# Will this change to a Trainium2 kernel pass its check?

The kernel runs 3 model parts in a row (whispd, granmoe, helium) on the 8 cores of one Trainium2 chip. It is written with Tile and Bass and kept as a source tree under src/, which a build step joins into one file. The check builds it, runs it in the instruction-level simulator with the race detector on, and compares the outputs with a reference. The source before the change passes.

## The change

~~~diff
--- a/src/common/context.py
+++ b/src/common/context.py
@@ -8,19 +8,16 @@
         self.t = arena.place(nc, placings)
         self.ps, self.pb = arena.banks(psum)
         self._sems = {}
-        rank = {e: e.partition_id() for e in (self.pe, self.act)}
-        self.at = SimpleNamespace(
-            act_rows=self.act.snap(rank[self.act] // 4 * 96),
-            pe_half=self.pe.snap(rank[self.pe] // 4 * 768),
-            pe_mask=self.pe.snap(96 - rank[self.pe] // 4 * 96),
-            pe_column=self.pe.snap(rank[self.pe] % 4 * 256),
-        )
     def sem(self, name):
-        if name not in self._sems:
-            self._sems[name] = self.tc.alloc_semaphore(name)
-        return self._sems[name]
-    def remote(self, name):
         if name not in self._sems:
             self._sems[name] = self.tc.alloc_semaphore(name, fresh=True)
         return self._sems[name]
+    def locate(self):
+        pe, act = self.pe.partition_id(), self.act.partition_id()
+        self.at = SimpleNamespace(
+            act_rows=self.act.snap(act // 4 * 96),
+            pe_half=self.pe.snap(pe // 4 * 768),
+            pe_mask=self.pe.snap(96 - pe // 4 * 96),
+            pe_column=self.pe.snap(pe % 4 * 256),
+        )
 
--- a/src/common/exchange.py
+++ b/src/common/exchange.py
@@ -1,21 +1,23 @@
 from src.common import routes
 LANDED = 16
+def meet(k):
+    k.pool.remote_sem_update_broadcast(k.sem("meet"), k.sem("meet.left"), replica_group_size=8)
 def gather(k, name, out, src, pattern, **sizes):
-    return k.pool.remote_dma_broadcast_einops(out, src, k.remote(name), k.sem(name + ".left"), repeat=pattern, sizes=sizes or None)
+    return k.pool.remote_dma_broadcast_einops(out, src, k.sem(name), k.sem(name + ".left"), repeat=pattern, sizes=sizes or None)
 def scatter(k, name, out, src, pattern, **sizes):
-    return k.pool.remote_dma_broadcast_einops(out, src, k.remote(name), k.sem(name + ".left"), rearrange=pattern, sizes=sizes or None)
+    return k.pool.remote_dma_broadcast_einops(out, src, k.sem(name), k.sem(name + ".left"), rearrange=pattern, sizes=sizes or None)
 def within_half(k, name, out_of_group, src):
-    landed, left = k.remote(name), k.sem(name + ".left")
+    landed, left = k.sem(name), k.sem(name + ".left")
     for arm, rank in routes.arms(k):
         for member in range(4):
             routes.send(k, arm, rank // 4 * 4 + member, out_of_group(rank % 4), src, landed, left)
 def across_halves(k, name, out_src):
-    landed, left = k.remote(name), k.sem(name + ".left")
+    landed, left = k.sem(name), k.sem(name + ".left")
     for arm, rank in routes.arms(k):
         for out, src in out_src:
             routes.send(k, arm, rank ^ 4, out, src, landed, left)
 def landed(k, engine, name, count=LANDED):
-    engine.wait_ge(k.remote(name), count)
+    engine.wait_ge(k.sem(name), count)
 def left(k, engine, *sends):
     for name, count in sends:
         engine.wait_ge(k.sem(name + ".left"), count)
--- a/src/common/vectors.py
+++ b/src/common/vectors.py
@@ -1,6 +1,6 @@
-def fetch(k, group, rows):
+def fetch(k, engine, group, rows):
     for out, src in rows:
-        k.act.dma_start(out=out, in_=src).then_inc(k.sem(f"vec.{group}"), 16)
+        engine.dma_start(out=out, in_=src).then_inc(k.sem(f"vec.{group}"), 16)
 def by_partition(vector, chunks):
     return vector.rearrange("(p c) -> p c", c=chunks)
 def as_row(vector):
--- a/src/granmoe/loads.py
+++ b/src/granmoe/loads.py
@@ -2,8 +2,8 @@
 from src.granmoe.config import BLOCKS, EXPERTS
 def vectors(k):
     gain = k.ins["granmoe_g_m"]
-    rows = [Load(f"moe_gain.{s}", k.t.moe_gain_in[:, s : s + n], gain[f : f + 128 * n].rearrange("(p c) -> p c", c=n)) for s, f, n in BLOCKS]
-    return rows + [Load("gates", k.t.gates[:], k.ins["granmoe_gates"][:, :])]
+    rows = [(k.t.moe_gain_in[:, s : s + n], gain[f : f + 128 * n].rearrange("(p c) -> p c", c=n)) for s, f, n in BLOCKS]
+    return rows + [(k.t.gates[:], k.ins["granmoe_gates"][:, :])]
 def weights(k):
     out = []
     for e in range(EXPERTS):
--- a/src/granmoe/tokens.py
+++ b/src/granmoe/tokens.py
@@ -1,18 +1,15 @@
 from src.common import exchange
 from src.common.kinds import ADD, FN, MUL
 from src.common.order import wait
-from src.common.stream import need
 from src.common.transpose import turn
-from src.granmoe.config import BLOCKS, CHUNKS, D, EPS, HEAD, TAIL
+from src.granmoe.config import CHUNKS, D, EPS, HEAD, TAIL
 LO, HI = (0, 6, 1, 7, 2), (3, 4, 5)
 ORDER = (0, 3, 6, 1, 4, 7, 5, 2)
 def ready(k, engine, slot):
     name, done = ("moe.lo", LO) if slot in LO else ("moe.hi", HI)
     wait(k, engine, (name, done.index(slot) + 1))
-def gain(k, index):
-    for s, _, _ in BLOCKS:
-        need(k, k.dve, index, f"moe_gain.{s}")
-    need(k, k.dve, index, "gates")
+def gain(k):
+    wait(k, k.dve, ("vec.granmoe", 64))
     k.dve.tensor_copy(out=k.t.moe_gain[:], in_=k.t.moe_gain_in[:]).then_inc(k.sem("moe.gain"), 1)
 def turned(k):
     t = k.t
--- a/src/helium/attend.py
+++ b/src/helium/attend.py
@@ -41,7 +41,7 @@
     for g in range(2):
         k.dve.tensor_copy(out=t.mix_h[:, E * g : E * g + E], in_=out[32 * g : 32 * g + B, :]).then_inc(k.sem("hel.mixed"), 1)
     wait(k, k.pe, ("hel.mixed", 2))
-    turn(k.pe, [(k.pb[5][0:16, B * j : B * j + B], t.mix_h[:, 16 * j : 16 * j + 16]) for j in range(16)], t.ident).then_inc(k.sem("hel.mt"), 1)
+    turn(k.pe, [(k.pb[5][0:16, B * j : B * j + B], t.mix_h[:, j:256:16]) for j in range(16)], t.ident).then_inc(k.sem("hel.mt"), 1)
     wait(k, k.dve, ("hel.mt", 1))
     k.dve.tensor_copy(out=t.mix_ht[:], in_=k.pb[5][0:16, 0 : 16 * B]).then_inc(k.sem("hel.sent"), 1)
     wait(k, k.pool, ("hel.sent", 1))
--- a/src/helium/cache.py
+++ b/src/helium/cache.py
@@ -9,11 +9,10 @@
     for i, tensor in enumerate((k.t.q_sparse, k.t.p_sparse)):
         wait(k, k.pool, ("cache.zero", i))
         k.pool.memset(tensor[:], 0.0).then_inc(k.sem("cache.zero"), 1)
-def rotation(k, index):
+def rotation(k):
     t, dve, d = k.t, k.dve, k.sem("rot.dve")
     even, odd = slice(0, 127, 2), slice(1, 128, 2)
-    for name in ("hel_gain", "cos.0", "cos.1", "sin.0", "sin.1"):
-        need(k, dve, index, name)
+    wait(k, dve, ("vec.helium", 80))
     dve.tensor_copy(out=t.hel_gain[:], in_=t.hel_gain_in[:]).then_inc(d, 1)
     dve.tensor_reduce(out=t.turn_by[:, 0:1], in_=t.ident[:, even], axis=FREE, op=ADD).then_inc(d, 1)
     dve.tensor_copy(out=t.turn_by[:, 3:4], in_=t.cos_in[:]).then_inc(d, 1)
--- a/src/helium/loads.py
+++ b/src/helium/loads.py
@@ -2,23 +2,22 @@
 READ = (("moe.turned", 2),)
 def vectors(k):
     t = k.t
-    rows = [Load("hel_gain", t.hel_gain_in[:].rearrange("p (h c) -> p h c", h=2), k.ins["helium_g_a"].rearrange("(h p c) -> p h c", h=2, c=8))]
+    rows = [(t.hel_gain_in[:].rearrange("p (h c) -> p h c", h=2), k.ins["helium_g_a"].rearrange("(h p c) -> p h c", h=2, c=8))]
     for out, name in ((t.cos_in, "cos"), (t.sin_in, "sin")):
         src = k.ins["helium_" + name].rearrange("o i -> i o")
-        rows += [Load(f"{name}.{odd}", out[odd:128:2, :], src) for odd in (0, 1)]
+        rows += [(out[odd:128:2, :], src) for odd in (0, 1)]
     return rows
 def weights(k):
     t = k.t
     wqkv = t.wqkv[:].rearrange("p (h c) n -> p h c n", h=2)
     proj = lambda name: k.ins["helium_w_" + name].rearrange("(h p c) n -> p h c n", h=2, c=8)
     cache = lambda name: k.ins[f"helium_{name}_past"].rearrange("b o s e -> s (b o) e")
-    out = [Load("k_cache", t.k_cache[:], cache("k"), READ)]
+    out = []
     for name, lo, hi in (("q", 0, 256), ("k", 256, 384), ("v", 384, 512)):
         for h in range(2):
             out.append(Load(f"w{name}_h.{h}", wqkv[:, h, :, lo:hi], proj(name)[:, h], READ))
+    out.append(Load("k_cache", t.k_cache[:], cache("k"), READ))
     out.append(Load("v_cache", t.v_cache[:], cache("v"), READ))
-    for r in range(8):
-        src = k.ins["helium_w_o"][256 * r : 256 * r + 256, :].rearrange("(j e) n -> e j n", e=16)
-        out.append(Load(f"woh.{r}", t.woh[16 * r : 16 * r + 16], src, READ))
+    out.append(Load("woh", t.woh[:], k.ins["helium_w_o"].rearrange("(p j) n -> p j n", j=16), READ))
     return out
 
--- a/src/helium/output.py
+++ b/src/helium/output.py
@@ -11,8 +11,7 @@
     chain(k.pe, k.ps[6][0:B, 0:256], pairs, opens=True)
 def emit(k, index):
     t = k.t
-    for r in range(8):
-        need(k, k.pe, index, f"woh.{r}")
+    need(k, k.pe, index, "woh")
     exchange.landed(k, k.pe, "mix_h")
     chain(k.pe, k.ps[6][0:B, 0:256], [(t.mix_hall[:, j, :], t.woh[:, j, :]) for j in range(16)]).then_inc(k.sem("hel.y"), 1)
     wait(k, k.dve, ("hel.y", 1))
--- a/src/schedule.py
+++ b/src/schedule.py
@@ -8,21 +8,32 @@
 from src.helium import tokens as helium_tokens
 from src.whispd import cross_attn, cross_kv, cross_q, handover, loads, mlp, norms, out_proj, qkv, self_attn
 def emit(k):
-    every = loads.weights(k) + granmoe_loads.vectors(k) + helium_loads.vectors(k) + granmoe_loads.weights(k) + helium_loads.weights(k)
+    every = loads.weights(k) + granmoe_loads.weights(k) + helium_loads.weights(k)
     index = {load.name: i for i, load in enumerate(every)}
-    tables.logs(k)
-    vectors.fetch(k, "first", loads.first(k))
-    consts.emit(k)
-    stream.issue(k, every, 0)
+    enter(k, every)
     whispd(k, index)
     granmoe(k, index)
     helium(k, index)
     settle(k)
+def enter(k, every):
+    vectors.fetch(k, k.act, "gain", loads.group(k, "gain"))
+    stream.issue(k, every[:1], 0)
+    vectors.fetch(k, k.sp, "qkv", loads.group(k, "qkv"))
+    stream.issue(k, every[1:], 1)
+    tables.logs(k)
+    k.locate()
+    consts.emit(k)
+    exchange.meet(k)
+    for name in ("kv", "cross", "mlp"):
+        vectors.fetch(k, k.pool, name, loads.group(k, name))
+    vectors.fetch(k, k.pool, "granmoe", granmoe_loads.vectors(k))
+    vectors.fetch(k, k.pool, "helium", helium_loads.vectors(k))
 def whispd(k, index):
     t = k.t
     k.pe.wait_ge(k.sem("consts.pool"), 1)
-    warm.spin(k, 30)
+    warm.spin(k, 24)
     qkv.seed(k)
+    warm.spin(k, 8)
     norms.enter(k, index)
     qkv.emit(k, index)
     cross_kv.turned(k, 0, index)
@@ -31,33 +42,38 @@
     self_attn.shift(k)
     cross_kv.project(k, 0, index)
     self_attn.mix(k)
+    cross_kv.copies(k, 0)
     cross_kv.turned(k, 1, index)
     self_attn.turned(k)
     out_proj.gather(k, "heads", t.mix_t, t.mix_all, ("self.dve", 5))
     out_proj.seed_x(k, index)
-    cross_kv.project(k, 1, index)
-    cross_kv.turned(k, 2, index)
-    cross_kv.project(k, 2, index)
+    for i in (1, 2):
+        cross_kv.project(k, i, index)
+        cross_kv.copies(k, i)
+        cross_kv.turned(k, i + 1, index)
     cross_kv.piece(k, 0)
-    norms.other_gains(k, index)
-    cross_kv.turned(k, 3, index)
+    norms.other_gains(k)
     out_proj.project(k, "heads", index, "wo", t.mix_all)
+    cross_q.seed(k)
     cross_kv.project(k, 3, index)
     norms.before_cross(k)
-    cross_q.seed(k, index)
+    cross_kv.copies(k, 3)
     cross_kv.turned(k, 4, index)
     cross_kv.project(k, 4, index)
     cross_q.emit(k, index)
+    cross_kv.copies(k, 4)
     cross_kv.turned(k, 5, index)
     cross_kv.project(k, 5, index)
+    cross_kv.copies(k, 5)
     cross_kv.piece(k, 1)
-    out_proj.seed_bias(k, index)
+    out_proj.seed_bias(k)
     cross_attn.emit(k)
     cross_attn.finish(k)
     out_proj.gather(k, "heads2", t.mix_t2, t.mix_all2, ("cross.mix_t", 1))
+    mlp.seed(k)
+    warm.spin(k, 24, bank=3)
     consts.emit_folds(k)
     out_proj.project(k, "heads2", index, "wco", t.mix_all2)
-    mlp.seed(k, index)
     norms.before_mlp(k)
     tables.gelu(k)
     mlp.up(k, index)
@@ -66,19 +82,17 @@
     mlp.down(k, index)
     handover.emit(k)
 def granmoe(k, index):
-    granmoe_tokens.gain(k, index)
-    cache.rotation(k, index)
+    granmoe_tokens.gain(k)
+    cache.rotation(k)
     cache.zeros(k)
     granmoe_tokens.turned(k)
     granmoe_tokens.factor(k)
     tables.silu(k)
     granmoe_tokens.eighth(k)
-    experts.emit(k, index, between=lambda e: [fold.chunk(k, c, index) for c in range(3 * e - 6, min(3 * e - 3, 8)) if e >= 2])
+    experts.emit(k, index, between=lambda e: [fold.chunk(k, c, index) for c in range(4 * e - 4, 4 * e) if e < 3])
     combine.part(k)
 def helium(k, index):
     tables.logs(k)
-    for c in range(6, 8):
-        fold.chunk(k, c, index)
     for n in range(3):
         cache.keys(k, n, index)
     helium_tokens.emit(k)
@@ -93,7 +107,8 @@
     output.emit(k, index)
 def settle(k):
     once = ("kv.in0", "kv.in1", "slices", "y0", "tok_a", "tok_b", "y1_in", "y1", "mix_h", "y2")
-    exchange.left(k, k.pool, ("heads", 64), ("heads2", 64), *((name, 16) for name in once[:-1]))
+    exchange.landed(k, k.pool, "meet")
+    exchange.left(k, k.pool, ("meet", 16), ("heads", 64), ("heads2", 64), *((name, 16) for name in once[:-1]))
     exchange.landed(k, k.pool, "y1")
     exchange.left(k, k.pool, (once[-1], 16))
     exchange.landed(k, k.pool, "y2")
--- a/src/whispd/cross_attn.py
+++ b/src/whispd/cross_attn.py
@@ -69,7 +69,7 @@
     mixed = k.ps[6][0:ROWS, 0 : HEADS * WIDE].rearrange("q (h e) -> q h e", h=HEADS)
     softmax.divide(k.dve, t.mixed[:].rearrange("q (h e) -> q h e", h=HEADS), mixed, t.inverse[:], k.sem("cross.div"), 0)
     wait(k, k.pe, ("cross.div", 2))
-    turn(k.pe, [(k.pb[2][0:32, j * 96 : j * 96 + 96], t.mixed[:, 32 * j : 32 * j + 32]) for j in range(6)], t.ident).then_inc(k.sem("cross.turned"), 1)
+    turn(k.pe, [(k.pb[2][0:32, j * 96 : j * 96 + 96], t.mixed[:, j:192:6]) for j in range(6)], t.ident).then_inc(k.sem("cross.turned"), 1)
     wait(k, k.dve, ("cross.turned", 1))
     k.dve.tensor_copy(out=t.mix_t2[:], in_=k.pb[2][0:32, 0:576]).then_inc(k.sem("cross.mix_t"), 1)
 
--- a/src/whispd/cross_kv.py
+++ b/src/whispd/cross_kv.py
@@ -18,7 +18,7 @@
     if i == 0:
         need(k, k.pe, index, "wck")
         need(k, k.pe, index, "wcv")
-        wait(k, k.pe, ("qkv.dve", 2))
+        wait(k, k.pe, ("qkv.dve", 2), ("vec.kv", 48))
     wait(k, k.pe, ("kv.out", 3 * i))
     for n, (out, cols) in enumerate(pair_and_third(ps, 128)):
         row(k.pe, out, t.rows[0:1, B_CK + cols.start : B_CK + cols.stop], t.ones[0:1, 0:128], opens=n == 0)
@@ -27,8 +27,9 @@
     for out, cols in pair_and_third(ps, 128):
         chain(k.pe, out, [(t.wck[:, c, cols], mem_t[:, c, :]) for c in range(6)])
     chain(k.pe, ps[:, 256:448], [(mem_t[:, c, :], t.wcv[:, c, :]) for c in range(6)]).then_inc(k.sem("kv.pe"), 1)
+def copies(k, i):
+    t, ps, out = k.t, k.ps[5], k.sem("kv.out")
     wait(k, k.dve, ("kv.pe", i + 1))
-    out = k.sem("kv.out")
     k.dve.tensor_copy(out=t.keys_c[0:E, i, 0:3:2, :], in_=ps[0:E, 0:256].rearrange("e (h r) -> e h r", h=2)).then_inc(out, 1)
     k.dve.tensor_copy(out=t.keys_c[0:E, i, 1, :], in_=ps[E : 2 * E, 0:128]).then_inc(out, 1)
     k.dve.tensor_copy(out=t.values_c[:, i, :, 0:E], in_=ps[:, 256:448].rearrange("r (h e) -> r h e", h=HEADS)).then_inc(out, 1)
--- a/src/whispd/cross_q.py
+++ b/src/whispd/cross_q.py
@@ -1,10 +1,11 @@
 from src.common.matmul import chain, row
+from src.common.order import wait
 from src.common.prenorm import ORDER, ready
 from src.common.stream import need
 from src.whispd.config import B_CQ, E
 from src.whispd.qkv import pair_and_third
-def seed(k, index):
-    need(k, k.pe, index, "b_cq")
+def seed(k):
+    wait(k, k.pe, ("vec.cross", 48))
     for i, (out, cols) in enumerate(pair_and_third(k.ps[4], 96)):
         row(k.pe, out, k.t.rows[0:1, B_CQ + cols.start : B_CQ + cols.stop], k.t.ones[0:1, 0:96], opens=i == 0)
 def emit(k, index):
--- a/src/whispd/loads.py
+++ b/src/whispd/loads.py
@@ -8,15 +8,17 @@
     if name in GAINS:
         return k.t.gains_in[:, GAINS[name] : GAINS[name] + 6], by_partition(src[:], 6)
     return k.t.rows[0:1, ROWS[name] : ROWS[name] + src.shape[0]], as_row(src[:])
-def first(k):
-    return [vector(k, name) for name in ("g_a", "b_a", "b_q", "b_k", "b_v", "b_ck", "b_cv", "b_o")]
-def _vectors(k, *names):
-    return [Load(name, *vector(k, name)) for name in names]
-def _heads(k, dst, name):
-    return [Load(dst, getattr(k.t, dst)[:], k.ins["whispd_" + name].rearrange("(p c) n -> p c n", c=6))]
-def _out(k, dst, name):
-    w, src = getattr(k.t, dst), k.ins["whispd_" + name]
-    return [Load(f"{dst}.{g}", w[32 * g : 32 * g + 32], src[192 * g : 192 * g + 192, :].rearrange("(j e) n -> e j n", e=32)) for g in range(4)]
+GROUPS = {
+    "gain": ("g_a", "b_a"),
+    "qkv": ("b_q", "b_k", "b_v"),
+    "kv": ("b_ck", "b_cv", "b_o"),
+    "cross": ("g_c", "b_c", "b_cq"),
+    "mlp": ("b_co", "g_m", "b_m", "b_up", "b_down"),
+}
+def group(k, name):
+    return [vector(k, v) for v in GROUPS[name]]
+def _heads(k, dst, name, after=()):
+    return [Load(dst, getattr(k.t, dst)[:], k.ins["whispd_" + name].rearrange("(p c) n -> p c n", c=6), after)]
 def weights(k):
     mem = k.ins["whispd_mem"].rearrange("(i p) d -> p i d", p=128)
     return [
@@ -28,12 +30,10 @@
         *_heads(k, "wck", "w_ck"),
         *_heads(k, "wcv", "w_cv"),
         Load("mem.1", k.t.mem[:, 3:6, :], mem[:, 3:6, :]),
-        *_out(k, "wo", "w_o"),
-        *_vectors(k, "g_c", "b_c", "b_cq"),
+        *_heads(k, "wo", "w_o"),
         *_heads(k, "wcq", "w_cq"),
-        *_out(k, "wco", "w_co"),
-        *_vectors(k, "b_co", "g_m", "b_m", "b_up", "b_down"),
-        Load("wup", k.t.wup[:], k.ins["whispd_w_up"].rearrange("(p c) n -> p c n", c=6)),
+        *_heads(k, "wco", "w_co", (("heads", 64),)),
+        *_heads(k, "wup", "w_up", (("kv.in1", 16),)),
         Load("wdown", k.t.wdown[:], k.ins["whispd_w_down"].rearrange("(m p) n -> p m n", p=128)),
     ]
 
--- a/src/whispd/mlp.py
+++ b/src/whispd/mlp.py
@@ -6,10 +6,8 @@
 from src.common.stream import need
 from src.whispd.config import B_DOWN, B_UP, ROWS
 from src.whispd.out_proj import HALVES
-def seed(k, index):
+def seed(k):
     t = k.t
-    need(k, k.pe, index, "b_up")
-    need(k, k.pe, index, "b_down")
     for m in range(6):
         row(k.pe, _hidden(k, m), t.rows[0:1, B_UP + 128 * m : B_UP + 128 * m + 128], t.ones[0:1, 0:96], opens=m % 3 == 0)
     for bank, lo, hi in HALVES:
--- a/src/whispd/norms.py
+++ b/src/whispd/norms.py
@@ -1,4 +1,5 @@
 from src.common import prenorm
+from src.common.order import wait
 from src.common.stream import need
 from src.whispd import config as c
 from src.whispd.out_proj import residual
@@ -10,15 +11,14 @@
     tiles = [[(t.x[:, i, lo : lo + 384], lo, []) for lo in (0, 384)] for i in range(2)]
     prenorm.statistics(k, "ln_a", tiles)
     prenorm.normalize(k, "ln_a", tiles)
-    k.dve.wait_ge(k.sem("vec.first"), 128)
+    k.dve.wait_ge(k.sem("vec.gain"), 32)
     k.dve.tensor_copy(out=t.gains[:, 0:12], in_=t.gains_in[:, 0:12]).then_inc(k.sem("gains.dve"), 1)
     k.dve.wait_ge(k.sem("gains.dve"), 1)
     k.act.wait_ge(k.sem("gains.dve"), 1)
     ready = [[("ln_a.dve", 8 + 2 * i), ("consts.pool", 1)] for i in range(2)]
     prenorm.transposed(k, "ln_a", 2, _of(k, c.GAIN_A), _of(k, c.BIAS_A), 2, t.h_t, ready)
-def other_gains(k, index):
-    for name in ("g_c", "b_c", "g_m", "b_m"):
-        need(k, k.dve, index, name)
+def other_gains(k):
+    wait(k, k.dve, ("vec.cross", 48), ("vec.mlp", 80))
     k.dve.tensor_copy(out=k.t.gains[:, 12:36], in_=k.t.gains_in[:, 12:36]).then_inc(k.sem("gains.dve"), 1)
     k.dve.wait_ge(k.sem("gains.dve"), 2)
     k.act.wait_ge(k.sem("gains.dve"), 2)
--- a/src/whispd/out_proj.py
+++ b/src/whispd/out_proj.py
@@ -7,14 +7,14 @@
 HALVES = ((0, 0, 512), (1, 512, 768))
 def seed_x(k, index):
     need(k, k.pe, index, "x")
+    wait(k, k.pe, ("vec.kv", 48))
     x = k.t.x[:].rearrange("q p d -> q (p d)")
     for bank, lo, hi in HALVES:
         out = k.ps[bank][0:ROWS, 0 : hi - lo]
         chain(k.pe, out, [(k.t.ident[0:ROWS, 0:ROWS], x[:, ds(k.at.pe_half + lo, hi - lo)])], opens=True)
         row(k.pe, out, k.t.ones[0:1, 0:96], k.t.rows[0:1, B_O + lo : B_O + hi])
-def seed_bias(k, index):
-    need(k, k.pe, index, "b_co")
-    wait(k, k.pe, ("ln_c.dve", 5), ("ln_c.act", 3))
+def seed_bias(k):
+    wait(k, k.pe, ("vec.mlp", 80), ("ln_c.dve", 5), ("ln_c.act", 3))
     for bank, lo, hi in HALVES:
         row(k.pe, k.ps[bank][0:ROWS, 0 : hi - lo], k.t.ones[0:1, 0:96], k.t.rows[0:1, B_CO + lo : B_CO + hi])
 def gather(k, name, src, out, after):
@@ -22,8 +22,7 @@
     exchange.within_half(k, name, lambda g: out[32 * g : 32 * g + 32].rearrange("p j q -> p (j q)"), src[:])
 def project(k, name, index, weights, mixed):
     w = getattr(k.t, weights)
-    for g in range(4):
-        need(k, k.pe, index, f"{weights}.{g}")
+    need(k, k.pe, index, weights)
     exchange.landed(k, k.pe, name, 4 * 16)
     for bank, lo, hi in HALVES:
         chain(k.pe, k.ps[bank][0:ROWS, 0 : hi - lo], [(mixed[:, j, :], w[:, j, lo:hi]) for j in range(6)]).then_inc(k.sem(name + ".pe"), 1)
--- a/src/whispd/qkv.py
+++ b/src/whispd/qkv.py
@@ -8,7 +8,7 @@
     return ((bank[:, 0:n], slice(0, 2 * E)), (bank[0:E, n : 2 * n], slice(2 * E, 3 * E)))
 def seed(k):
     t, ps = k.t, k.ps
-    wait(k, k.pe, ("vec.first", 128), ("consts.dve", 2))
+    wait(k, k.pe, ("vec.qkv", 48), ("consts.dve", 2))
     for bank, first in ((4, B_Q), (5, B_K)):
         for i, (out, cols) in enumerate(pair_and_third(ps[bank], 192)):
             row(k.pe, out, t.rows[0:1, first + cols.start : first + cols.stop], t.ones[0:1, 0:192], opens=i == 0)
--- a/src/whispd/self_attn.py
+++ b/src/whispd/self_attn.py
@@ -58,7 +58,7 @@
 def turned(k):
     t, done = k.t, k.sem("self.pe")
     wait(k, k.pe, ("self.dve", 4))
-    turn(k.pe, [(k.pb[2][0:32, j * 96 : j * 96 + 96], t.mixed[:, 32 * j : 32 * j + 32]) for j in range(6)], t.ident).then_inc(done, 1)
+    turn(k.pe, [(k.pb[2][0:32, j * 96 : j * 96 + 96], t.mixed[:, j:192:6]) for j in range(6)], t.ident).then_inc(done, 1)
     k.dve.wait_ge(done, 7)
     k.dve.tensor_copy(out=t.mix_t[:], in_=k.pb[2][0:32, 0:576]).then_inc(k.sem("self.dve"), 1)
 
~~~

## Review

The diff replaces many load waits with group semaphores, adds two warm.spin calls, one of them with bank=3, and moves the copies of cross_kv. Which files hold the placements, the warm helper, the stream helper and the order helper that the diff calls?

~~~text
$ wc -l src/*
    1 src/NAME
  206 src/build.py
   35 src/common/arena.py
   36 src/common/consts.py
   25 src/common/context.py
   21 src/common/exchange.py
   15 src/common/kinds.py
    9 src/common/matmul.py
    3 src/common/order.py
   15 src/common/plan.py
   58 src/common/prenorm.py
   12 src/common/routes.py
   14 src/common/softmax.py
   16 src/common/stream.py
    6 src/common/tables.py
    6 src/common/transpose.py
    7 src/common/vectors.py
    3 src/common/warm.py
   28 src/granmoe/combine.py
   10 src/granmoe/config.py
   59 src/granmoe/experts.py
   15 src/granmoe/loads.py
   33 src/granmoe/plan.py
   61 src/granmoe/tokens.py
   48 src/helium/attend.py
   35 src/helium/cache.py
   11 src/helium/config.py
   16 src/helium/fold.py
   23 src/helium/loads.py
   21 src/helium/output.py
   45 src/helium/plan.py
   31 src/helium/qkv.py
   26 src/helium/tokens.py
   23 src/main.py
   99 src/schedule.py
   13 src/whispd/config.py
   74 src/whispd/cross_attn.py
   42 src/whispd/cross_kv.py
   21 src/whispd/cross_q.py
   18 src/whispd/handover.py
   38 src/whispd/loads.py
   47 src/whispd/mlp.py
   28 src/whispd/norms.py
   31 src/whispd/out_proj.py
   59 src/whispd/plan.py
   44 src/whispd/qkv.py
   63 src/whispd/self_attn.py
 1550 total
~~~

The list names src/common/warm.py, arena.py, stream.py, order.py, and the plans. The diff adds warm.spin(k, 8) after qkv.seed and warm.spin(k, 24, bank=3) before the heads2 projection. What does warm.py write by default and under bank=3, and which lines of src/ use PSUM banks 2, 3, 6, 7 or computed ones?

~~~text
$ grep -rnE 'warm|spin|bank=|p[sb]\[[23679a-z]|p[sb]\[.*for|self\.p[sb]|def (spin|banks)|in range\(n|k\.p[sb]$' src
src/schedule.py:1:from src.common import consts, exchange, stream, tables, vectors, warm
src/schedule.py:24:    warm.spin(k, 30)
src/common/warm.py:1:def spin(k, count, bank=7):
src/common/warm.py:3:        k.pe.matmul(k.ps[bank][:, 0:128], lhsT=k.t.ident[:], rhs=k.t.ident[:], start=True, stop=True, skip_group_check=True)
src/common/arena.py:26:def banks(psum):
src/common/context.py:9:        self.ps, self.pb = arena.banks(psum)
src/common/prenorm.py:40:            dst = k.pb[bank + part]
src/common/prenorm.py:46:        src = k.pb[bank][:, c * rows : (c + 1) * rows]
src/common/prenorm.py:50:        src = k.pb[bank + 1][:, (c - 3) * rows : (c - 2) * rows]
src/whispd/cross_attn.py:13:    bank = k.ps[2 + r % RING]
src/whispd/cross_attn.py:51:        last = chain(k.pe, k.ps[6][0:ROWS, h * WIDE : h * WIDE + WIDE], [(t.probs_c[:, h, i, :], t.values_c[:, i, h, :])], opens=h == 0 and i == 0)
src/whispd/cross_attn.py:69:    mixed = k.ps[6][0:ROWS, 0 : HEADS * WIDE].rearrange("q (h e) -> q h e", h=HEADS)
src/whispd/cross_attn.py:72:    turn(k.pe, [(k.pb[2][0:32, j * 96 : j * 96 + 96], t.mixed[:, 32 * j : 32 * j + 32]) for j in range(6)], t.ident).then_inc(k.sem("cross.turned"), 1)
src/whispd/cross_attn.py:74:    k.dve.tensor_copy(out=t.mix_t2[:], in_=k.pb[2][0:32, 0:576]).then_inc(k.sem("cross.mix_t"), 1)
src/whispd/cross_kv.py:13:    turn(k.pe, [(k.pb[7][:, c * 128 : c * 128 + 128], t.mem[:, i, c:768:6]) for c in range(6)], t.ident).then_inc(k.sem("kv.turned"), 1)
src/whispd/cross_kv.py:15:    k.act.copy(out=t.mem_t[:, i % 2], in_=k.pb[7][:, 0:768].rearrange("p (c r) -> p c r", c=6)).then_inc(k.sem("kv.mem_t"), 1)
src/whispd/cross_kv.py:29:    chain(k.pe, ps[:, 256:448], [(mem_t[:, c, :], t.wcv[:, c, :]) for c in range(6)]).then_inc(k.sem("kv.pe"), 1)
src/whispd/handover.py:12:        chain(k.pe, k.ps[2 + bank][0:24, 0 : hi - lo], [(t.fold24[:], t.slices[:, lo:hi])], opens=True).then_inc(k.sem("hand.pe"), 1)
src/whispd/handover.py:14:    k.act.copy(out=t.own[:, 0:512], in_=k.ps[2][0:24, :]).then_inc(k.sem("hand.act"), 1)
src/whispd/handover.py:16:    k.dve.tensor_copy(out=t.own[:, 512:768], in_=k.ps[3][0:24, 0:256]).then_inc(k.sem("hand.dve"), 1)
src/whispd/mlp.py:16:        row(k.pe, k.ps[6 + bank][0:ROWS, 0 : hi - lo], t.quarter[0:1, 0:96], t.rows[0:1, B_DOWN + lo : B_DOWN + hi], opens=True)
src/whispd/mlp.py:36:        k.act.mul(k.t.quarter_x[:, lo:hi], k.ps[bank][0:ROWS, 0 : hi - lo], 0.25).then_inc(k.sem("mlp.quarter"), 1)
src/whispd/mlp.py:43:            last = chain(k.pe, k.ps[6 + bank][0:ROWS, 0 : hi - lo], [(t.hid_t[:, m, :], t.wdown[:, m, lo:hi])])
src/whispd/mlp.py:47:        k.dve.tensor_tensor(out=t.part[:, lo:hi], in0=k.ps[6 + bank][0:ROWS, 0 : hi - lo], in1=t.quarter_x[:, lo:hi], op=ADD).then_inc(k.sem("mlp.part"), 1)
src/whispd/self_attn.py:15:        chain(pe, ps[bank][0:ROWS, 0 : n * 192].rearrange("q (h r) -> q h r", h=n), [(ident, wide)], opens=True)
src/whispd/self_attn.py:17:            last = chain(pe, ps[bank][0:ROWS, i * 192 : i * 192 + 192], [(t.queries[0:E, h, :], t.keys[0:E, h, :])])
src/whispd/self_attn.py:23:    softmax.negated_max(k.dve, t.neg[:, 0:2], ps[2][0:ROWS, 0:384].rearrange("q (h r) -> q h r", h=2)).then_inc(dve, 1)
src/whispd/self_attn.py:25:    softmax.negated_max(k.dve, t.neg[:, 2:3], ps[3][0:ROWS, 0:192]).then_inc(dve, 1)
src/whispd/self_attn.py:28:        last = softmax.max_row(pe, ps[6][E : E + 1, h * 96 : h * 96 + 96], t.neg[:, h : h + 1], t.ident)
src/whispd/self_attn.py:31:    k.act.copy(out=t.queries[E : E + 1], in_=ps[6][E : E + 1, 0:288].rearrange("e (h q) -> e h q", h=3)).then_inc(k.sem("self.act"), 1)
src/whispd/self_attn.py:38:        chain(pe, ps[bank][0:ROWS, 0:288].rearrange("r (h q) -> r h q", h=3), [(t.ident[0:ROWS, 0:ROWS], hidden)], opens=True)
src/whispd/self_attn.py:42:            last = chain(pe, ps[bank][0:ROWS, h * 96 : h * 96 + 96], [(t.keys[:, h, j * 96 : j * 96 + 96], t.queries[:, h, :])])
src/whispd/self_attn.py:45:        softmax.weights(k.act, t.probs[:, j, :], ps[bank][0:ROWS, 0:288], SCALE).then_inc(k.sem("self.act"), 1)
src/whispd/self_attn.py:53:            last = chain(pe, ps[6][0:ROWS, h * WIDE : h * WIDE + WIDE], [(t.probs[:, j, h * 96 : h * 96 + 96], t.values[:, j, h, :])], opens=j == 0 and h == 0)
src/whispd/self_attn.py:56:    mixed = ps[6][0:ROWS, 0 : HEADS * WIDE].rearrange("q (h e) -> q h e", h=HEADS)
src/whispd/self_attn.py:61:    turn(k.pe, [(k.pb[2][0:32, j * 96 : j * 96 + 96], t.mixed[:, 32 * j : 32 * j + 32]) for j in range(6)], t.ident).then_inc(done, 1)
src/whispd/self_attn.py:63:    k.dve.tensor_copy(out=t.mix_t[:], in_=k.pb[2][0:32, 0:576]).then_inc(k.sem("self.dve"), 1)
src/whispd/out_proj.py:12:        out = k.ps[bank][0:ROWS, 0 : hi - lo]
src/whispd/out_proj.py:19:        row(k.pe, k.ps[bank][0:ROWS, 0 : hi - lo], k.t.ones[0:1, 0:96], k.t.rows[0:1, B_CO + lo : B_CO + hi])
src/whispd/out_proj.py:29:        chain(k.pe, k.ps[bank][0:ROWS, 0 : hi - lo], [(mixed[:, j, :], w[:, j, lo:hi]) for j in range(6)]).then_inc(k.sem(name + ".pe"), 1)
(77 lines in all)
~~~

warm.py line 3 writes columns 0 to 127 of the chosen bank with start=True and no wait of its own; mlp.seed is now ahead of the spin on bank 3, and mlp.py line 16 seeds bank 6 and its neighbour. Which banks does _hidden in mlp.py pick, and what waits guard mlp.seed?

~~~text
$ cat -n src/whispd/mlp.py | sed -n '1,47p'
1	from src.common import exchange
2	from src.common.kinds import ADD, FN
3	from src.common.matmul import chain, row
4	from src.common.order import wait
5	from src.common.prenorm import ORDER, ready
6	from src.common.stream import need
7	from src.whispd.config import B_DOWN, B_UP, ROWS
8	from src.whispd.out_proj import HALVES
9	def seed(k, index):
10	    t = k.t
11	    need(k, k.pe, index, "b_up")
12	    need(k, k.pe, index, "b_down")
13	    for m in range(6):
14	        row(k.pe, _hidden(k, m), t.rows[0:1, B_UP + 128 * m : B_UP + 128 * m + 128], t.ones[0:1, 0:96], opens=m % 3 == 0)
15	    for bank, lo, hi in HALVES:
16	        row(k.pe, k.ps[6 + bank][0:ROWS, 0 : hi - lo], t.quarter[0:1, 0:96], t.rows[0:1, B_DOWN + lo : B_DOWN + hi], opens=True)
17	def _hidden(k, m):
18	    return k.ps[4 + m // 3][:, m % 3 * 96 : m % 3 * 96 + 96]
19	def up(k, index):
20	    t = k.t
21	    need(k, k.pe, index, "wup")
22	    for m in range(6):
23	        for c in ORDER:
24	            if m == 0:
25	                ready(k, k.pe, "ln_m", c)
26	            last = chain(k.pe, _hidden(k, m), [(t.wup[:, c, 128 * m : 128 * m + 128], t.h_t[:, c, 0:96])])
27	        if m % 3 == 2:
28	            last.then_inc(k.sem("mlp.up"), 1)
29	    exchange.left(k, k.act, ("kv.in0", 16), ("kv.in1", 16))
30	    for i in range(2):
31	        wait(k, k.act, ("mlp.up", i + 1))
32	        k.act.activation(out=t.hid_t[:, 3 * i : 3 * i + 3, :], in_=k.ps[4 + i][:, 0:288].rearrange("f (m q) -> f m q", m=3), func=FN.Gelu_apprx_tanh).then_inc(k.sem("mlp.act"), 1)
33	def quarter(k):
34	    wait(k, k.act, ("ln_m.dve", 5), ("ln_m.act", 3))
35	    for bank, lo, hi in HALVES:
36	        k.act.mul(k.t.quarter_x[:, lo:hi], k.ps[bank][0:ROWS, 0 : hi - lo], 0.25).then_inc(k.sem("mlp.quarter"), 1)
37	def down(k, index):
38	    t = k.t
39	    need(k, k.pe, index, "wdown")
40	    for bank, lo, hi in HALVES:
41	        for m in range(6):
42	            wait(k, k.pe, ("mlp.act", m // 3 + 1))
43	            last = chain(k.pe, k.ps[6 + bank][0:ROWS, 0 : hi - lo], [(t.hid_t[:, m, :], t.wdown[:, m, lo:hi])])
44	        last.then_inc(k.sem("mlp.down"), 1)
45	    for bank, lo, hi in HALVES:
46	        wait(k, k.dve, ("mlp.down", bank + 1), ("mlp.quarter", bank + 1))
47	        k.dve.tensor_tensor(out=t.part[:, lo:hi], in0=k.ps[6 + bank][0:ROWS, 0 : hi - lo], in1=t.quarter_x[:, lo:hi], op=ADD).then_inc(k.sem("mlp.part"), 1)
~~~

The earlier grep on banks showed cross_attn.py line 13 taking a bank 2 + r % RING and lines 69 to 74 reading banks 6 and 2. What do those banks hold when cross_attn.finish ends, and which waits of PE and the readers order them before mlp.seed and the spin on bank 3?

~~~text
$ cat -n src/whispd/cross_attn.py | sed -n '1,74p'
1	from concourse import mybir
2	from src.common import exchange, softmax
3	from src.common.kinds import FREE
4	from src.common.matmul import chain
5	from src.common.order import wait
6	from src.common.transpose import turn
7	from src.whispd.config import E, HEADS, ROWS, SCALE, TILES, WIDE
8	ROUNDS = 3
9	RING = 3
10	SHIFTED = (5, 7)
11	def scores(k, r):
12	    t, (h, j) = k.t, divmod(r, ROUNDS)
13	    bank = k.ps[2 + r % RING]
14	    if r == 0:
15	        wait(k, k.pe, ("cq.act", 2), ("kv.out", 18))
16	    if r in (1, 2):
17	        exchange.landed(k, k.pe, f"kv.in{r - 1}", 16)
18	    if r >= RING:
19	        before, step = divmod(r - RING, ROUNDS)
20	        wait(k, k.pe, ("cross.max", 4 * before + step + 1))
21	    chain(k.pe, bank[0:ROWS, :].rearrange("q (i r) -> q i r", i=4), [(t.queries_c[0:E, h, :], t.keys_c[0:E, 4 * j : 4 * j + 4, h, :])], opens=True).then_inc(k.sem("cross.s"), 1)
22	    k.dve.wait_ge(k.sem("cross.s"), r + 1)
23	    softmax.negated_max(k.dve, t.neg9[:, r : r + 1], bank[0:ROWS, :]).then_inc(k.sem("cross.max"), 1)
24	    if j == ROUNDS - 1:
25	        k.dve.wait_ge(k.sem("cross.max"), 4 * h + 3)
26	        k.dve.tensor_reduce(out=t.neg[:, h : h + 1], in_=t.neg9[:, 3 * h : 3 * h + 3], axis=FREE, op=mybir.AluOpType.min).then_inc(k.sem("cross.max"), 1)
27	def max_row(k, h):
28	    t = k.t
29	    wait(k, k.pe, ("cross.max", 4 * h + 4), ("cross.exp", max(ROUNDS * h - 1, 0)), ("kv.mem_t", 6))
30	    src = k.ps[SHIFTED[ROUNDS * h % 2]][E : E + 1, h * 96 : h * 96 + 96]
31	    softmax.max_row(k.pe, src, t.neg[:, h : h + 1], t.ident).then_inc(k.sem("cross.r"), 1)
32	    k.act.wait_ge(k.sem("cross.r"), h + 1)
33	    k.act.copy(out=t.queries_c[E : E + 1, h, :], in_=src).then_inc(k.sem("cross.row"), 1)
34	def shifted(k, h, j):
35	    t, u = k.t, ROUNDS * h + j
36	    bank = k.ps[SHIFTED[u % 2]]
37	    if u >= 2:
38	        wait(k, k.pe, ("cross.exp", u - 1))
39	    wait(k, k.pe, ("cross.row", h + 1))
40	    for i in range(4):
41	        last = k.pe.matmul(bank[:, i * 96 : i * 96 + 96], lhsT=t.keys_c[:, 4 * j + i, h, :], rhs=t.queries_c[:, h, :], start=i == 0, stop=True, skip_group_check=True)
42	    last.then_inc(k.sem("cross.st"), 1)
43	    k.act.wait_ge(k.sem("cross.st"), u + 1)
44	    out = t.probs_c[:, h, 4 * j : 4 * j + 4, :]
45	    softmax.weights(k.act, out, bank[:, 0:384].rearrange("r (i q) -> r i q", i=4), SCALE).then_inc(k.sem("cross.exp"), 1)
46	def mix(k, h):
47	    t = k.t
48	    for i in range(TILES):
49	        if i % 4 == 0:
50	            wait(k, k.pe, ("cross.exp", ROUNDS * h + i // 4 + 1))
51	        last = chain(k.pe, k.ps[6][0:ROWS, h * WIDE : h * WIDE + WIDE], [(t.probs_c[:, h, i, :], t.values_c[:, i, h, :])], opens=h == 0 and i == 0)
52	    if h == HEADS - 1:
53	        last.then_inc(k.sem("cross.pv"), 1)
54	def emit(k):
55	    for r in range(6):
56	        scores(k, r)
57	    for h in range(HEADS):
58	        max_row(k, h)
59	        for j in range(ROUNDS):
60	            shifted(k, h, j)
61	            if h == 0 and j > 0:
62	                scores(k, 5 + j)
63	        mix(k, h)
64	        if h == 0:
65	            scores(k, 8)
66	def finish(k):
67	    t = k.t
68	    wait(k, k.dve, ("cross.pv", 1))
69	    mixed = k.ps[6][0:ROWS, 0 : HEADS * WIDE].rearrange("q (h e) -> q h e", h=HEADS)
70	    softmax.divide(k.dve, t.mixed[:].rearrange("q (h e) -> q h e", h=HEADS), mixed, t.inverse[:], k.sem("cross.div"), 0)
71	    wait(k, k.pe, ("cross.div", 2))
72	    turn(k.pe, [(k.pb[2][0:32, j * 96 : j * 96 + 96], t.mixed[:, 32 * j : 32 * j + 32]) for j in range(6)], t.ident).then_inc(k.sem("cross.turned"), 1)
73	    wait(k, k.dve, ("cross.turned", 1))
74	    k.dve.tensor_copy(out=t.mix_t2[:], in_=k.pb[2][0:32, 0:576]).then_inc(k.sem("cross.mix_t"), 1)
~~~

mlp.py line 18 places _hidden in banks 4 and 5, so the bank 3 spin does not touch it; cross_attn.py lines 14 to 50 show the cross.max and cross.exp waits, and line 71 the cross.div wait. The diff also moves fold chunks to experts with e below 3, whose range for e=0 is negative. For which e does experts.py call between, and on what do its PE waits depend?

~~~text
$ cat -n src/granmoe/experts.py | sed -n '1,59p'
1	from src.common import exchange
2	from src.common.kinds import FN, MUL
3	from src.common.matmul import chain
4	from src.common.order import wait
5	from src.common.stream import need
6	from src.common.transpose import turn
7	from src.granmoe import tokens
8	from src.granmoe.config import BLOCKS, EXPERTS
9	def products(k, e, slots, index):
10	    t, ring, order = k.t, e % 2, tokens.ORDER
11	    begun = {max(s for s, _, _ in BLOCKS if s <= slot) for slot in order[: order.index(slots[0])]}
12	    for slot in slots:
13	        if e == 0:
14	            tokens.ready(k, k.pe, slot)
15	        first = max(s for s, _, _ in BLOCKS if s <= slot)
16	        for w, bank, done, used in (("wg", 4, "moe.g", "moe.silu"), ("wu", 6, "moe.u", "moe.hid")):
17	            if slot == order[0] and e >= 2:
18	                wait(k, k.pe, (used, e - 1))
19	            if first not in begun:
20	                need(k, k.pe, index, f"{w}{e}.{first}")
21	            last = k.pe.matmul(k.ps[bank + ring][:, :], lhsT=t.h_m[:, slot, :], rhs=getattr(t, f"{w}{e}")[:, slot, :], start=slot == order[0], stop=slot == order[-1], skip_group_check=True)
22	            if slot == order[-1]:
23	                last.then_inc(k.sem(done), 1)
24	        begun.add(first)
25	def hidden(k, e):
26	    t, ring = k.t, e % 2
27	    wait(k, k.act, ("moe.g", e + 1), ("moe.hid", max(e - 1, 0)), ("moe.rs", 2))
28	    k.act.activation(out=t.silu[:, ring, :], in_=k.ps[4 + ring][:, :], func=FN.Silu, scale=t.moe_rstd[:, 0:1]).then_inc(k.sem("moe.silu"), 1)
29	    wait(k, k.dve, ("moe.u", e + 1), ("moe.silu", e + 1), ("moe.t", max(e - 1, 0)), ("moe.gated", 1))
30	    k.dve.scalar_tensor_tensor(out=t.hidden[:, ring, :], in0=k.ps[6 + ring][:, :], scalar=t.gated[:, e : e + 1], in1=t.silu[:, ring, :], op0=MUL, op1=MUL).then_inc(k.sem("moe.hid"), 1)
31	def turned(k, e):
32	    t, ring = k.t, e % 2
33	    wait(k, k.pe, ("moe.hid", e + 1), ("moe.hid_t", max(e - 1, 0)))
34	    turn(k.pe, [(k.pb[2 + ring][:, 128 * c : 128 * c + 128], t.hidden[:, ring, c:512:4]) for c in range(4)], t.ident).then_inc(k.sem("moe.t"), 1)
35	    wait(k, k.dve, ("moe.t", e + 1))
36	    if e == 0:
37	        exchange.left(k, k.dve, ("slices", 16), ("y0", 16), ("heads", 64), ("heads2", 64))
38	    k.dve.tensor_copy(out=t.hidden_t[:, ring], in_=k.pb[2 + ring][:, 0:512].rearrange("f (c t) -> f c t", c=4)).then_inc(k.sem("moe.hid_t"), 1)
39	def down(k, e, index):
40	    t = k.t
41	    need(k, k.pe, index, f"wd{e}")
42	    wait(k, k.pe, ("moe.hid_t", e + 1))
43	    for n in (0, 1):
44	        last = chain(k.pe, k.ps[n][:, :], [(t.hidden_t[:, e % 2, c, :], getattr(t, f"wd{e}")[:, c, 512 * n : 512 * n + 512]) for c in range(4)], opens=e == 0)
45	        if e == EXPERTS - 1:
46	            last.then_inc(k.sem("moe.y"), 1)
47	def emit(k, index, between):
48	    order = tokens.ORDER
49	    products(k, 0, order, index)
50	    hidden(k, 0)
51	    for e in range(1, EXPERTS):
52	        products(k, e, order[:5], index)
53	        turned(k, e - 1)
54	        products(k, e, order[5:], index)
55	        hidden(k, e)
56	        between(e)
57	        down(k, e - 1, index)
58	    turned(k, EXPERTS - 1)
59	    down(k, EXPERTS - 1, index)
~~~

The diff turns every chunk of fold into work for early experts and reorders the Loads in helium/loads.py. Which Loads with which after waits stand in the queue, which lines of src/ need them, and how does stream.issue use their numbers?

~~~text
$ grep -rnE '^def (issue|need|chunk)|enumerate\(loads|Load\(f?"?(e|w|k|v)|after|stream\.|"load|fold.*(bank|ps\[)|READ|need\(k, k\.pe, index, (f"|"w[qkv])|load\.|wqkv|QUEUE|namedtuple|BLOCKS =' src
src/schedule.py:12:    index = {load.name: i for i, load in enumerate(every)}
src/schedule.py:16:    stream.issue(k, every, 0)
src/common/stream.py:3:    def __init__(self, name, dst, src, after=()):
src/common/stream.py:4:        self.name, self.dst, self.src, self.after = name, dst, src, after
src/common/stream.py:6:    return k.sem(f"stream.{i % RING}")
src/common/stream.py:7:def issue(k, loads, first):
src/common/stream.py:8:    for i, load in enumerate(loads, first):
src/common/stream.py:9:        for name, count in load.after:
src/common/stream.py:13:        k.sp.dma_start(out=load.dst, in_=load.src).then_inc(slot(k, i), 16)
src/common/stream.py:14:def need(k, engine, index, name):
src/whispd/cross_kv.py:11:    need(k, k.pe, index, f"mem.{i // PIECE}")
src/whispd/out_proj.py:20:def gather(k, name, src, out, after):
src/whispd/out_proj.py:21:    wait(k, k.pool, after)
src/whispd/out_proj.py:26:        need(k, k.pe, index, f"{weights}.{g}")
src/whispd/loads.py:36:        Load("wup", k.t.wup[:], k.ins["whispd_w_up"].rearrange("(p c) n -> p c n", c=6)),
src/whispd/loads.py:37:        Load("wdown", k.t.wdown[:], k.ins["whispd_w_down"].rearrange("(m p) n -> p m n", p=128)),
src/granmoe/experts.py:20:                need(k, k.pe, index, f"{w}{e}.{first}")
src/granmoe/experts.py:41:    need(k, k.pe, index, f"wd{e}")
src/granmoe/config.py:4:BLOCKS = ((0, 0, 2), (2, 256, 4), (6, 768, 2))
src/granmoe/loads.py:14:        out.append(Load(f"wd{e}", getattr(k.t, f"wd{e}")[:], k.ins["granmoe_w_down"][e].rearrange("(p c) n -> p c n", c=4)))
src/helium/output.py:15:        need(k, k.pe, index, f"woh.{r}")
src/helium/plan.py:6:    ("wqkv", [128, 16, 512], BF16),
src/helium/fold.py:5:def chunk(k, c, index):
src/helium/fold.py:14:    k.act.activation(out=t.second[:], in_=t.wqkv[:, CHUNKS + c, :], func=FN.Copy, scale=t.hel_gain[:, CHUNKS + c : CHUNKS + c + 1]).then_inc(k.sem("fold.act"), 1)
src/helium/fold.py:16:    k.dve.scalar_tensor_tensor(out=t.wqkv[:, c, :], in0=t.wqkv[:, c, :], scalar=t.hel_gain[:, c : c + 1], in1=t.second[:], op0=MUL, op1=ADD).then_inc(k.sem("fold.dve"), 1)
src/helium/loads.py:2:READ = (("moe.turned", 2),)
src/helium/loads.py:12:    wqkv = t.wqkv[:].rearrange("p (h c) n -> p h c n", h=2)
src/helium/loads.py:15:    out = [Load("k_cache", t.k_cache[:], cache("k"), READ)]
src/helium/loads.py:18:            out.append(Load(f"w{name}_h.{h}", wqkv[:, h, :, lo:hi], proj(name)[:, h], READ))
src/helium/loads.py:19:    out.append(Load("v_cache", t.v_cache[:], cache("v"), READ))
src/helium/loads.py:22:        out.append(Load(f"woh.{r}", t.woh[16 * r : 16 * r + 16], src, READ))
src/helium/qkv.py:11:        last = pe.matmul(k.ps[4][0:B, :], lhsT=t.h_h[:, c, :], rhs=t.wqkv[:, c, :], start=c == 0, stop=c == CHUNKS - 1, skip_group_check=True)
~~~

experts.py lines 51 to 56 call between from e=1, so the negative range is never used; the Load lines showed no after for wd, and the other granmoe Loads were not shown. Pool now writes gates, moe_gain_in, hel_gain_in, cos_in and sin_in early. Where are these and gains_in, rows, wup and wco placed, and with which RING does slot wait?

~~~text
$ grep -rnE 'RING|wait_ge\(slot|^    \("(moe_gain_in|gates|hel_gain_in|cos_in|sin_in|gains_in|rows|wup|wco|wo|wdown|ident|mem|mem_t|quarter|fold24|w[gud][0-9])"|"(moe_gain_in|gates|hel_gain_in|cos_in|sin_in|gains_in|rows|wup|wco)"' src
src/schedule.py:59:    out_proj.project(k, "heads2", index, "wco", t.mix_all2)
src/common/stream.py:1:RING = 10
src/common/stream.py:6:    return k.sem(f"stream.{i % RING}")
src/common/stream.py:11:        if i >= RING:
src/common/stream.py:12:            k.sp.wait_ge(slot(k, i), 16 * (i // RING))
src/common/stream.py:16:    engine.wait_ge(slot(k, i), 16 * (i // RING + 1))
src/common/plan.py:4:    ("ident", [128, 128], BF16),
src/common/plan.py:6:    ("quarter", [1, 96], BF16),
src/common/plan.py:9:    ("fold24", [96, 24], BF16),
src/whispd/cross_attn.py:9:RING = 3
src/whispd/cross_attn.py:13:    bank = k.ps[2 + r % RING]
src/whispd/cross_attn.py:18:    if r >= RING:
src/whispd/cross_attn.py:19:        before, step = divmod(r - RING, ROUNDS)
src/whispd/mlp.py:21:    need(k, k.pe, index, "wup")
src/whispd/plan.py:8:    ("mem", [128, 6, 768], BF16),
src/whispd/plan.py:11:    ("wo", [128, 6, 768], BF16),
src/whispd/plan.py:13:    ("wco", [128, 6, 768], BF16),
src/whispd/plan.py:14:    ("wup", [128, 6, 768], BF16),
src/whispd/plan.py:15:    ("wdown", [128, 6, 768], BF16),
src/whispd/plan.py:18:    ("rows", [1, 4224], BF16),
src/whispd/plan.py:19:    ("gains_in", [128, 36], BF16),
src/whispd/plan.py:43:    ("mem_t", [128, 2, 6, 128], BF16),
src/whispd/loads.py:34:        *_out(k, "wco", "w_co"),
src/whispd/loads.py:36:        Load("wup", k.t.wup[:], k.ins["whispd_w_up"].rearrange("(p c) n -> p c n", c=6)),
src/granmoe/tokens.py:15:    need(k, k.dve, index, "gates")
src/granmoe/plan.py:6:    ("moe_gain_in", [128, 8], BF16),
src/granmoe/plan.py:8:    ("gates", [128, 4], BF16),
src/granmoe/loads.py:6:    return rows + [Load("gates", k.t.gates[:], k.ins["granmoe_gates"][:, :])]
src/helium/plan.py:22:    ("hel_gain_in", [128, 16], BF16),
src/helium/plan.py:24:    ("cos_in", [128, 1], BF16),
src/helium/plan.py:25:    ("sin_in", [128, 1], BF16),
~~~

The same diff gives wup a wait on kv.in1 and wco one on heads, which suggests shared bytes in the plan that grep listed as src/whispd/plan.py. Which tiles lie where, and over which others?

~~~text
$ cat -n src/whispd/plan.py | sed -n '1,59p'
1	from src.common import plan as shared
2	from src.common.arena import lay
3	from src.common.kinds import BF16, F32
4	STREAM, _ = lay("stream", 0, [
5	    ("wq", [128, 6, 192], BF16),
6	    ("wk", [128, 6, 192], BF16),
7	    ("wv", [128, 6, 192], BF16),
8	    ("mem", [128, 6, 768], BF16),
9	    ("wck", [128, 6, 192], BF16),
10	    ("wcv", [128, 6, 192], BF16),
11	    ("wo", [128, 6, 768], BF16),
12	    ("wcq", [128, 6, 192], BF16),
13	    ("wco", [128, 6, 768], BF16),
14	    ("wup", [128, 6, 768], BF16),
15	    ("wdown", [128, 6, 768], BF16),
16	])
17	CONSTS, CONSTS_END = lay("consts", shared.END, [
18	    ("rows", [1, 4224], BF16),
19	    ("gains_in", [128, 36], BF16),
20	    ("gains", [128, 36], F32),
21	])
22	STATE, STATE_END = lay("state", 0, [
23	    ("x", [96, 2, 768], BF16),
24	    ("xn", [96, 2, 768], BF16),
25	    ("h_t", [128, 6, 192], BF16),
26	    ("ln_stats", [96, 2, 2, 6], F32),
27	    ("ln_mean", [96, 2, 2], F32),
28	    ("ln_rstd", [96, 2], F32),
29	    ("ln_shift", [96, 1], F32),
30	    ("neg", [96, 3], BF16),
31	    ("neg9", [96, 9], F32),
32	    ("inverse", [96, 3], F32),
33	    ("queries", [65, 3, 96], BF16),
34	    ("keys", [65, 3, 192], BF16),
35	    ("values", [96, 2, 3, 65], BF16),
36	    ("probs", [96, 2, 288], BF16),
37	    ("mixed", [96, 192], BF16),
38	    ("mix_t", [32, 576], BF16),
39	    ("mix_all", [128, 6, 96], BF16),
40	    ("queries_c", [65, 3, 96], BF16),
41	    ("keys_c", [65, 12, 3, 128], BF16),
42	    ("values_c", [128, 12, 3, 65], BF16),
43	    ("mem_t", [128, 2, 6, 128], BF16),
44	    ("mix_t2", [32, 576], BF16),
45	    ("mix_all2", [128, 6, 96], BF16),
46	    ("slices", [96, 768], BF16),
47	])
48	AT = {name: at for name, _, _, _, at in STATE}
49	OVER_X, _ = lay("state", AT["x"], [("probs_c", [128, 3, 12, 96], BF16)])
50	OVER_PROBS, _ = lay("state", AT["x"], [("quarter_x", [96, 768], F32)])
51	OVER_KEYS, OVER_END = lay("state", AT["keys_c"], [
52	    ("y0", [96, 2, 768], BF16),
53	    ("hid_t", [128, 6, 96], BF16),
54	    ("part", [96, 768], BF16),
55	    ("own", [24, 768], BF16),
56	])
57	AT |= {name: at for name, _, _, _, at in OVER_KEYS}
58	assert OVER_END <= AT["values_c"]
59	PLACES = STREAM + CONSTS + STATE + OVER_X + OVER_PROBS + OVER_KEYS
~~~

STREAM and STATE list whispd tiles; stream.py line 12 waits only for the slot's earlier loads; where the early vectors lie is still open. The diff puts a bank 7 spin of 8 after qkv.seed. Which banks does qkv.seed seed for q, k and v, and is one of them bank 7?

~~~text
$ cat -n src/whispd/qkv.py | sed -n '1,44p'
1	from src.common.kinds import ds
2	from src.common.matmul import chain, row
3	from src.common.order import wait
4	from src.common.prenorm import ORDER, ready
5	from src.common.stream import need
6	from src.whispd.config import B_K, B_Q, B_V, E, ROWS
7	def pair_and_third(bank, n):
8	    return ((bank[:, 0:n], slice(0, 2 * E)), (bank[0:E, n : 2 * n], slice(2 * E, 3 * E)))
9	def seed(k):
10	    t, ps = k.t, k.ps
11	    wait(k, k.pe, ("vec.first", 128), ("consts.dve", 2))
12	    for bank, first in ((4, B_Q), (5, B_K)):
13	        for i, (out, cols) in enumerate(pair_and_third(ps[bank], 192)):
14	            row(k.pe, out, t.rows[0:1, first + cols.start : first + cols.stop], t.ones[0:1, 0:192], opens=i == 0)
15	    for j in range(2):
16	        row(k.pe, ps[6][0:ROWS, j * 192 : j * 192 + 192], t.ones[0:1, 0:96], t.rows[0:1, B_V : B_V + 192], opens=j == 0)
17	def emit(k, index):
18	    t, ps, pe = k.t, k.ps, k.pe
19	    done = k.sem("qkv.pe")
20	    for bank, name in ((4, "wq"), (5, "wk")):
21	        need(k, pe, index, name)
22	        for out, cols in pair_and_third(ps[bank], 192):
23	            for c in ORDER:
24	                if bank == 4 and cols.start == 0:
25	                    ready(k, pe, "ln_a", c)
26	                last = chain(pe, out, [(getattr(t, name)[:, c, cols], t.h_t[:, c, :])])
27	        last.then_inc(done, 1)
28	    need(k, pe, index, "wv")
29	    for j in range(2):
30	        last = chain(pe, ps[6][0:ROWS, j * 192 : j * 192 + 192], [(t.h_t[:, c, j * 96 : j * 96 + 96], t.wv[:, c, :]) for c in range(6)])
31	    last.then_inc(done, 1)
32	    copies(k)
33	def copies(k):
34	    t, ps, act, dve = k.t, k.ps, k.sem("qkv.act"), k.sem("qkv.dve")
35	    k.act.wait_ge(k.sem("qkv.pe"), 1)
36	    mine = ds(k.at.act_rows, 96)
37	    both = ps[4][0:E, 0:384].rearrange("e (h q) -> e h q", h=2)
38	    k.act.copy(out=t.queries[0:E, 0:3:2, :], in_=both[:, :, mine]).then_inc(act, 1)
39	    k.act.copy(out=t.queries[0:E, 1, :], in_=ps[4][E : 2 * E, mine]).then_inc(act, 1)
40	    k.dve.wait_ge(k.sem("qkv.pe"), 2)
41	    k.dve.tensor_copy(out=t.keys[0:E, 0:3:2, :], in_=ps[5][0:E, 0:384].rearrange("e (h r) -> e h r", h=2)).then_inc(dve, 1)
42	    k.dve.tensor_copy(out=t.keys[0:E, 1, :], in_=ps[5][E : 2 * E, 0:192]).then_inc(dve, 1)
43	    k.act.wait_ge(k.sem("qkv.pe"), 3)
44	    k.act.copy(out=t.values[:, :, :, 0:E], in_=ps[6][0:ROWS, 0:384].rearrange("r (j h e) -> r j h e", j=2, h=3)).then_inc(act, 1)
~~~

qkv.py lines 12 to 16 seed banks 4, 5 and 6, so the bank 7 spin harms no seed. Still open: which banks prenorm.transposed gets after cross_q.seed's bank 4, which banks consts.emit_folds and self attention use, and at which base the early vectors and second lie. Which lines of src/ set these?

~~~text
$ grep -rnE 'lay\(|transposed\(|lambda|def (emit_folds|piece|place)|for (bank|i|j), ?.* in \(|bank = |"(second|moe_gain|gates)"|hel_gain_in"|consts\.|fold24|wait\(k, k\.(act|dve), \("(fold|kv)|kv\.mem_t|def before_cross|ps\[0|pb\[0|consts\.py' src
src/schedule.py:15:    consts.emit(k)
src/schedule.py:23:    k.pe.wait_ge(k.sem("consts.pool"), 1)
src/schedule.py:58:    consts.emit_folds(k)
src/schedule.py:76:    experts.emit(k, index, between=lambda e: [fold.chunk(k, c, index) for c in range(3 * e - 6, min(3 * e - 3, 8)) if e >= 2])
src/common/arena.py:12:def lay(region, start, rows):
src/common/arena.py:20:def place(nc, placings):
src/common/consts.py:6:    p, d = k.sem("consts.pool"), k.sem("consts.dve")
src/common/consts.py:17:    wait(k, pool, ("consts.dve", 1))
src/common/consts.py:19:        wait(k, pool, ("consts.pool", step))
src/common/consts.py:23:        wait(k, pool, ("consts.pool", step))
src/common/consts.py:25:def emit_folds(k):
src/common/consts.py:26:    t, dve, d = k.t, k.dve, k.sem("consts.dve")
src/common/consts.py:31:        dve.tensor_reduce(out=t.fold24[:].rearrange("r (p a) -> r p a", p=2), in_=ident[0:96, 0:96].rearrange("r (p g a) -> r p a g", p=2, g=4), axis=FREE, op=ADD).then_inc(d, 1)
src/common/plan.py:3:PLACES, END = lay("consts", 0, [
src/common/plan.py:9:    ("fold24", [96, 24], BF16),
src/common/prenorm.py:35:def transposed(k, name, m, gain, bias, bank, out, ready_at):
src/common/prenorm.py:55:    transposed(k, name, 1, gain, bias, bank, out, [[(name + ".dve", 5), (name + ".act", 3)]])
src/whispd/cross_attn.py:13:    bank = k.ps[2 + r % RING]
src/whispd/cross_attn.py:29:    wait(k, k.pe, ("cross.max", 4 * h + 4), ("cross.exp", max(ROUNDS * h - 1, 0)), ("kv.mem_t", 6))
src/whispd/cross_attn.py:36:    bank = k.ps[SHIFTED[u % 2]]
src/whispd/cross_q.py:20:    k.act.copy(out=t.queries_c[0:E, 0:3:2, :], in_=ps[0:E, 0:192].rearrange("e (h q) -> e h q", h=2)).then_inc(k.sem("cq.act"), 1)
src/whispd/cross_kv.py:12:    wait(k, k.pe, ("kv.mem_t", i))
src/whispd/cross_kv.py:14:    wait(k, k.act, ("kv.turned", i + 1), ("kv.pe", max(i - 1, 0)))
src/whispd/cross_kv.py:15:    k.act.copy(out=t.mem_t[:, i % 2], in_=k.pb[7][:, 0:768].rearrange("p (c r) -> p c r", c=6)).then_inc(k.sem("kv.mem_t"), 1)
src/whispd/cross_kv.py:26:    wait(k, k.pe, ("kv.mem_t", i + 1))
src/whispd/cross_kv.py:30:    wait(k, k.dve, ("kv.pe", i + 1))
src/whispd/cross_kv.py:32:    k.dve.tensor_copy(out=t.keys_c[0:E, i, 0:3:2, :], in_=ps[0:E, 0:256].rearrange("e (h r) -> e h r", h=2)).then_inc(out, 1)
src/whispd/cross_kv.py:35:def piece(k, n):
src/whispd/cross_kv.py:38:    flat = lambda ap: ap.rearrange("p i h e -> p (i h e)")
src/whispd/handover.py:10:    wait(k, k.pe, ("consts.dve", 7))
src/whispd/handover.py:12:        chain(k.pe, k.ps[2 + bank][0:24, 0 : hi - lo], [(t.fold24[:], t.slices[:, lo:hi])], opens=True).then_inc(k.sem("hand.pe"), 1)
src/whispd/plan.py:4:STREAM, _ = lay("stream", 0, [
src/whispd/plan.py:17:CONSTS, CONSTS_END = lay("consts", shared.END, [
src/whispd/plan.py:22:STATE, STATE_END = lay("state", 0, [
src/whispd/plan.py:49:OVER_X, _ = lay("state", AT["x"], [("probs_c", [128, 3, 12, 96], BF16)])
src/whispd/plan.py:50:OVER_PROBS, _ = lay("state", AT["x"], [("quarter_x", [96, 768], F32)])
src/whispd/plan.py:51:OVER_KEYS, OVER_END = lay("state", AT["keys_c"], [
src/whispd/self_attn.py:11:    wait(k, pe, ("consts.pool", 5), ("qkv.act", 2), ("qkv.dve", 2))
src/whispd/self_attn.py:12:    for bank, heads in ((2, (0, 1)), (3, (2,))):
src/whispd/self_attn.py:49:    wait(k, pe, ("consts.dve", 3))
(68 lines in all)
~~~

self_attn.py line 12 uses banks 2 and 3 and consts.py line 31 is DVE work; the prenorm banks and the early vectors' bases were not shown. mlp.seed reads quarter (mlp.py line 16) and now precedes consts.emit_folds. Where does consts.py write quarter, ident and the fold masks, and with which counts?

~~~text
$ cat -n src/common/consts.py | sed -n '1,36p'
1	from src.common.kinds import ADD, FREE, GE, NE
2	from src.common.order import wait
3	HIDDEN = -float(2**100)
4	def emit(k):
5	    t, pool, dve = k.t, k.pool, k.dve
6	    p, d = k.sem("consts.pool"), k.sem("consts.dve")
7	    dve.memset(t.ident[:], 0.0)
8	    dve.memset(t.mask[:, 0:192], 0.0)
9	    dve.memset(t.mask[:, 192:288], HIDDEN)
10	    dve.memset(t.mask_t[:, 0:2, :], 0.0)
11	    dve.memset(t.mask_t[:, 2, :], HIDDEN).then_inc(d, 1)
12	    dve.memset(t.ones_col[:], 1.0)
13	    dve.memset(t.quarter[:], 0.25)
14	    dve.memset(t.ones[:], 1.0).then_inc(d, 1)
15	    dve.memset(t.values[:, :, :, 64], 1.0)
16	    dve.memset(t.values_c[:, 0:6, :, 64], 1.0).then_inc(d, 1)
17	    wait(k, pool, ("consts.dve", 1))
18	    for step, (out, op, sign, n) in enumerate(((t.ident[:], NE, 1, 128), (t.mask[:, 96:192], GE, 1, 96), (t.mask_t[:, 1, :], GE, -1, 96))):
19	        wait(k, pool, ("consts.pool", step))
20	        fill = 1.0 if op == NE else HIDDEN
21	        pool.affine_select(out=out, in_=out, compare_op=op, fill=fill, base=0, pattern=[[-sign, n]], channel_multiplier=sign).then_inc(p, 1)
22	    for step, out in enumerate((t.keys[64:65], t.keys_c[64:65]), 3):
23	        wait(k, pool, ("consts.pool", step))
24	        pool.memset(out, 1.0).then_inc(p, 1)
25	def emit_folds(k):
26	    t, dve, d = k.t, k.dve, k.sem("consts.dve")
27	    ident = t.ident
28	    dve.memset(t.pick_a[:], 0.0)
29	    dve.memset(t.pick_b[:], 0.0)
30	    with k.nc.allow_low_precision(reason="sums of one 1 and zeros"):
31	        dve.tensor_reduce(out=t.fold24[:].rearrange("r (p a) -> r p a", p=2), in_=ident[0:96, 0:96].rearrange("r (p g a) -> r p a g", p=2, g=4), axis=FREE, op=ADD).then_inc(d, 1)
32	        dve.tensor_reduce(out=t.fold16[:], in_=ident[:, :].rearrange("r (c i) -> r i c", i=16), axis=FREE, op=ADD).then_inc(d, 1)
33	        dve.drain()
34	        dve.tensor_reduce(out=t.pick_a[:, 0:16], in_=ident[:, :].rearrange("r (c i) -> r i c", i=16), axis=FREE, op=ADD)
35	        dve.tensor_reduce(out=t.pick_b[:, 16:24], in_=ident[0:64, 0:64].rearrange("r (c i) -> r i c", i=8), axis=FREE, op=ADD).then_inc(d, 1)
36	        dve.tensor_tensor(out=t.batch[:], in0=ident[0:64, 0:24], in1=ident[0:64, 32:56], op=ADD).then_inc(d, 1)
~~~

consts.py line 13 writes quarter before consts.dve 2, and emit_folds touches neither quarter nor a PSUM bank. Still open are the prenorm bank against the earlier cross_q.seed in bank 4, the places of the early vectors and of second, and the fold waits. Which lines in src/ decide these?

~~~text
$ grep -rnE 'prenorm\.[a-z]+\(|residual\(|_of\(|_END|AT\[|, lay|"second"|need\(k, k\.(act|dve)|(hel|moe)_gain(_in)?"|return .*p[sb]|def banks|bitcast|fold\.(act|dve)", |[A-Z]+(, [A-Z_]+)? = lay\(|"fold|mem_t\[|hi - lo\], 4|Load\(f"\{w' src
src/schedule.py:92:    output.residual(k)
src/common/arena.py:26:def banks(psum):
src/common/arena.py:27:    wide = psum[:, :].bitcast(BF16)
src/common/plan.py:3:PLACES, END = lay("consts", 0, [
src/common/plan.py:9:    ("fold24", [96, 24], BF16),
src/common/plan.py:10:    ("fold16", [128, 16], BF16),
src/common/exchange.py:4:    return k.pool.remote_dma_broadcast_einops(out, src, k.remote(name), k.sem(name + ".left"), repeat=pattern, sizes=sizes or None)
src/common/exchange.py:6:    return k.pool.remote_dma_broadcast_einops(out, src, k.remote(name), k.sem(name + ".left"), rearrange=pattern, sizes=sizes or None)
src/common/prenorm.py:52:def residual(k, name, tile, gain, bias, bank, out):
src/whispd/cross_kv.py:15:    k.act.copy(out=t.mem_t[:, i % 2], in_=k.pb[7][:, 0:768].rearrange("p (c r) -> p c r", c=6)).then_inc(k.sem("kv.mem_t"), 1)
src/whispd/cross_kv.py:17:    t, ps, mem_t = k.t, k.ps[5], k.t.mem_t[:, i % 2]
src/whispd/cross_kv.py:28:        chain(k.pe, out, [(t.wck[:, c, cols], mem_t[:, c, :]) for c in range(6)])
src/whispd/cross_kv.py:29:    chain(k.pe, ps[:, 256:448], [(mem_t[:, c, :], t.wcv[:, c, :]) for c in range(6)]).then_inc(k.sem("kv.pe"), 1)
src/whispd/mlp.py:18:    return k.ps[4 + m // 3][:, m % 3 * 96 : m % 3 * 96 + 96]
src/whispd/plan.py:4:STREAM, _ = lay("stream", 0, [
src/whispd/plan.py:17:CONSTS, CONSTS_END = lay("consts", shared.END, [
src/whispd/plan.py:22:STATE, STATE_END = lay("state", 0, [
src/whispd/plan.py:49:OVER_X, _ = lay("state", AT["x"], [("probs_c", [128, 3, 12, 96], BF16)])
src/whispd/plan.py:50:OVER_PROBS, _ = lay("state", AT["x"], [("quarter_x", [96, 768], F32)])
src/whispd/plan.py:51:OVER_KEYS, OVER_END = lay("state", AT["keys_c"], [
src/whispd/plan.py:58:assert OVER_END <= AT["values_c"]
src/whispd/out_proj.py:30:def residual(k, name):
src/whispd/out_proj.py:31:    return [(k.ps[bank][0:ROWS, 0 : hi - lo], lo, [(name + ".pe", bank + 1)]) for bank, lo, hi in HALVES]
src/whispd/norms.py:5:def _of(k, first):
src/whispd/norms.py:9:    need(k, k.dve, index, "x")
src/whispd/norms.py:11:    prenorm.statistics(k, "ln_a", tiles)
src/whispd/norms.py:12:    prenorm.normalize(k, "ln_a", tiles)
src/whispd/norms.py:18:    prenorm.transposed(k, "ln_a", 2, _of(k, c.GAIN_A), _of(k, c.BIAS_A), 2, t.h_t, ready)
src/whispd/norms.py:21:        need(k, k.dve, index, name)
src/whispd/norms.py:26:    prenorm.residual(k, "ln_c", residual(k, "heads"), _of(k, c.GAIN_C), _of(k, c.BIAS_C), 2, k.t.h_t[:, :, 0:96])
src/whispd/norms.py:28:    prenorm.residual(k, "ln_m", residual(k, "heads2"), _of(k, c.GAIN_M), _of(k, c.BIAS_M), 2, k.t.h_t[:, :, 0:96])
src/granmoe/tokens.py:14:        need(k, k.dve, index, f"moe_gain.{s}")
src/granmoe/tokens.py:15:    need(k, k.dve, index, "gates")
src/granmoe/plan.py:4:EXPERTS, _ = lay("experts", 0, [(f"{n}{e}", [128, 4, 1024] if n == "wd" else [128, 8, 512], BF16) for e in range(4) for n in ("wg", "wu", "wd")])
src/granmoe/plan.py:5:CONSTS, CONSTS_END = lay("consts", before.CONSTS_END, [
src/granmoe/plan.py:6:    ("moe_gain_in", [128, 8], BF16),
src/granmoe/plan.py:7:    ("moe_gain", [128, 8], F32),
src/granmoe/plan.py:14:LOW, LOW_END = lay("state", 0, [
src/granmoe/plan.py:21:assert LOW_END <= before.AT["keys_c"]
src/granmoe/plan.py:22:HIGH, HIGH_END = lay("state", before.AT["keys_c"] + 3072, [
(67 lines in all)
~~~

The last grep showed ln_a, ln_c and ln_m all pass bank 2 (norms.py lines 18, 26, 28); the first grep had shown bank + part in prenorm.py line 40 and bank + 1 in line 50. By the last grep moe_gain_in begins behind whispd's CONSTS_END (granmoe/plan.py line 5). It did not show the helium bases, the second tile or the fold waits; these stay open. Does the changed kernel pass the check?

## Verdict

1. The change regroups vector loads, permutes output weights, moves seeds and copies, adds spins and makes every semaphore fresh.
2. Spins: qkv.py 12-16 seeds banks 4, 5, 6, so bank 7 is harmless. mlp.py 13-18 seeds 4 to 7; the bank 3 spin misses them. Its last score reader is covered by cross.max 12 (cross_attn.py 29).
3. mlp.seed moves earlier: cross.max 12 covers bank 4, cross.exp 9 (line 50) banks 5 and 7, cross.div 2 (line 71) bank 6. consts.py 13 writes quarter before emit_folds.
4. cross_q.seed keeps bank 4: ln_c uses 2 and 3 (norms.py 26, prenorm.py 40).
5. Copies: kv.out 3*i still holds back project(i); mem_t reuse waits on kv.pe (cross_kv.py 14). Each copies(i) precedes project(i+1), so no cycle appears.
6. Weights: column 6p+j at partition 32g+p is row 6(32g+p)+j, the new wo and wco layout. For woh, 256r+16p+j is 16(16r+p)+j.
7. Counts: 2, 3, 3, 3, 5 loads give 32, 48, 48, 48, 80; granmoe has 3+1, so 64; helium 5, so 80.
8. Folds: between runs from e=1, giving chunks 0 to 7.
9. Open: the helium vector bases, second and the fold waits, the count of meet (settle waits for 16), and the supply of fresh semaphores. These weigh most and likely hold.

Forecast: passes.

## The check

~~~text
tile_stack_whispd_granmoe_helium.py: 45 modules, 1397 lines
Relative error of output 0 in the simulator: 4.668e-03
Relative error of output 1 in the simulator: 5.052e-03
Relative error of output 2 in the simulator: 6.073e-03
1 passed
~~~

## What the pass rests on

The check passed with relative errors of 4.668e-03, 5.052e-03 and 6.073e-03, but did not show why. The change puts copies(k, 0) behind self_attn.mix on DVE, while project(k, 1) refills bank 5 on PE. Does the wait on kv.out in cross_kv.project alone keep bank 5 from being overwritten before copies reads it?

The wait of PE on kv.out at 3 * i in cross_kv.project makes each refill of PSUM bank 5 follow the three DVE copies of the previous tile. The change delays those copies behind the DVE work of self_attn.mix and norms.before_cross. Without the wait, kv.mem_t orders PE only after ACT, and the self.dve 4 wait in self_attn.turned stands for DVE work before copies(k, 0). PE should then open bank 5 while the DVE reads remain unordered, and the race detector should stop the run with RaceCondition.

~~~diff
--- a/src/whispd/cross_kv.py
+++ b/src/whispd/cross_kv.py
@@ -19,7 +19,6 @@
         need(k, k.pe, index, "wck")
         need(k, k.pe, index, "wcv")
         wait(k, k.pe, ("qkv.dve", 2), ("vec.kv", 48))
-    wait(k, k.pe, ("kv.out", 3 * i))
     for n, (out, cols) in enumerate(pair_and_third(ps, 128)):
         row(k.pe, out, t.rows[0:1, B_CK + cols.start : B_CK + cols.stop], t.ones[0:1, 0:128], opens=n == 0)
     row(k.pe, ps[:, 256:448], t.ones[0:1, 0:128], t.rows[0:1, B_CV : B_CV + 192])
~~~

The build should succeed, and the simulator should stop with a RaceCondition on PSUM bank 5 between a PE matrix multiplication of cross_kv.project and a DVE tensor_copy of cross_kv.copies.

~~~text
tile_stack_whispd_granmoe_helium.py: 45 modules, 1396 lines
E   concourse.bass_interp.WorkerRaceCondition: Worker process crashed during simulation: 1 (exit code 1), 2 (exit code 1), 3 (exit code 1), 4 (exit code 1), 5 (exit code 1), 6 (exit code 1), 7 (exit code 1), 8 (exit code 1)
E   Worker 1 raised bass_rust.PsumBankConflict: PSUM bank conflict (core 0): PE WRITE(banks) and the earlier DVE READ(banks) both use PSUM bank 5, partitions 0-31, and nothing orders them: the earlier instruction is DVE instruction #33 and engine PE is only synchronized with DVE instructions through #30. Two engines may not access one 2048-byte PSUM bank within the same 32-partition quadrant at the same time, reads included and whether or not their bytes overlap (here partitions 0-127 on DVE and 0-127 on PE): the bank is one single-ported RAM per partition and the hardware does not arbitrate. On trn2 the NEFF runs to completion and NRT reports TRAINIUM_NC_ERROR_TYPE_PSUM_COLLISION (NRT_EXEC_COMPLETED_WITH_ERR, code 1004), a colliding read can return corrupted data and a colliding Activation or DVE write is mostly dropped; measured for every pairing of a PE write, an Activation read or write and a DVE read or write in one block, clean across quadrants and across banks. Order the two with a semaphore wait, or put them on different banks. (neuron-cc's scheduler fences such pairs, in a p
E   Prior Instruction I-602 : DVE TensorCopy out=[dt.bfloat16@timed_kernel/values_c_138_set:[[2340, 128], [65, 3], [1, 64]]] in=[dt.float32@banks_set+2816:[[4096, 128], [1, 192]]]  update:S[kv.out]++1 layer=timed_kernel
E   Current Instruction I-3192 :  PE Matmult out=[dt.float32@banks_set+2560:[[4096, 128], [1, 128]]] in=[dt.bfloat16@timed_kernel/ones_95_set:[[192, 1], [1, 128]], dt.bfloat16@timed_kernel/rows_116_set+768:[[4224, 1], [1, 128]]] start_tensor_calc=True stop_tensor_calc=True tile_size=(32, 128) tile_position=(0, 0)  layer=timed_kernel
E   Prior READ AP: PhysicalAccessPattern(ap=[[4096, 128], [1, 192]], offset=2816, dtype=dt.float32, dynamic_ap_info=None, memref='banks', memsetref='banks_set', shape_register=None, bass_ap=None)
E   Current WRITE AP: PhysicalAccessPattern(ap=[[4096, 128], [1, 128]], offset=2560, dtype=dt.float32, dynamic_ap_info=None, memref='banks', memsetref='banks_set', shape_register=None, bass_ap=None)
E   Prior Instruction Traceback:
E     File "test_sim_stack_whispd_granmoe_helium.py", line 1161, in test_tile_stack_whispd_granmoe_helium
E       _rtest()
E     File "test_sim_stack_whispd_granmoe_helium.py", line 867, in test_tile_stack_whispd_granmoe_helium
E       _ret = tile_stack_whispd_granmoe_helium_kernel(tc, ins, outs)
E     File "src/main.py:19, in tile_stack_whispd_granmoe_helium_kernel
E       schedule__emit(k)
E     File "src/schedule.py:14, in schedule__emit
E       schedule__whispd(k, index)
E     File "src/schedule.py:45, in schedule__whispd
E       whispd_cross_kv__copies(k, 0)
E     File "src/whispd/cross_kv.py:34, in whispd_cross_kv__copies
E       k.dve.tensor_copy(out=t.values_c[:, i, :, 0:whispd_config__E], in_=ps[:, 256:448].rearrange("r (h e) -> r h e", h=whispd_config__HEADS)).then_inc(out, 1)
E   Current Instruction Traceback:
E     File "test_sim_stack_whispd_granmoe_helium.py", line 1161, in test_tile_stack_whispd_granmoe_helium
E       _rtest()
E     File "test_sim_stack_whispd_granmoe_helium.py", line 867, in test_tile_stack_whispd_granmoe_helium
E       _ret = tile_stack_whispd_granmoe_helium_kernel(tc, ins, outs)
E     File "src/main.py:19, in tile_stack_whispd_granmoe_helium_kernel
E       schedule__emit(k)
E     File "src/schedule.py:14, in schedule__emit
E       schedule__whispd(k, index)
E     File "src/schedule.py:51, in schedule__whispd
E       whispd_cross_kv__project(k, i, index)
E     File "src/whispd/cross_kv.py:23, in whispd_cross_kv__project
E       common_matmul__row(k.pe, out, t.rows[0:1, whispd_config__B_CK + cols.start : whispd_config__B_CK + cols.stop], t.ones[0:1, 0:128], opens=n == 0)
E     File "src/common/matmul.py:7, in common_matmul__row
E       return common_matmul__chain(pe, out, [(ones, bias)], opens)
E     File "src/common/matmul.py:4, in common_matmul__chain
E       last = pe.matmul(out, lhsT=lhs_t, rhs=rhs, start=opens and i == 0, stop=i == len(pairs) - 1, skip_group_check=True)
E   (The other workers' errors are in this exception's `raised`, and on stderr.)
1 failed
~~~

## Why

In src/whispd/cross_kv.py, the change moves the three DVE copies out of project into copies, and in src/schedule.py self_attn.mix now stands between project(k, 0) and copies(k, 0). Each copy increments kv.out, and project keeps its PE wait on kv.out at 3 * i before it refills PSUM bank 5. The changed kernel passed with that wait. With the wait removed, worker 1 raised PsumBankConflict on bank 5, between the values_c copy of copies(k, 0) and the first bias row of a later project. The runs do not isolate the spins, the vector groups or the permuted weights.

In these runs, PE's refill of bank 5 held when it waited for the kv.out increments of the previous tile's copies, and failed when that wait was gone.

Read before the verdict: src/whispd/mlp.py:1-47, src/whispd/cross_attn.py:1-74, src/granmoe/experts.py:1-59, src/whispd/plan.py:1-59, src/whispd/qkv.py:1-44, src/common/consts.py:1-36.
